# Will this change to a Trainium2 kernel pass its check?

The kernel runs 4 model parts in a row (aimv2, gmlpb, mamba370, rnnt) on the 8 cores of one Trainium2 chip. It is written with Tile and Bass and kept as a source tree under src/, which a build step joins into one file. The check builds it, runs it in the instruction-level simulator with the race detector on, and compares the outputs with a reference. The source before the change passes.

## The change

~~~diff
--- a/src/aimv2/front.py
+++ b/src/aimv2/front.py
@@ -126,5 +126,5 @@
             flips = [lambda sec, n=n, step=step: step(sec, self.s[n][:, 0:FREE], self.cs[n]) for n, step in enumerate(own)]
             self.rounds(SPLIT, ROWS + 2, Filler(flips))
 SPLIT = 8
-LAG = 3
+LAG = 2
 
--- a/src/common/stream.py
+++ b/src/common/stream.py
@@ -8,18 +8,39 @@
     def __init__(self, env):
         self.env = env
         self.sems = [env.tc.alloc_semaphore(f"load{n}") for n in range(RING)]
+        self.slots = [[env.tc.alloc_semaphore(f"piece{turn}{n}") for n in range(FLIGHT)] for turn in range(2)]
         self.count, self.gate = 0, None
     def hold(self, gate):
         self.gate = gate
+    def _begin(self, done):
+        section = self.env.tc.tile_critical(name=f"load{self.count}", done=done)
+        gate, self.count, self.gate = self.gate, self.count + 1, None
+        return section, gate
     def load(self, tile, *pairs):
-        env, sync, sem = self.env, self.env.nc.sync, self.sems[self.count % RING]
-        with env.tc.tile_critical(name=f"load{self.count}", done={(sem, 16 * len(pairs)): [tile]}):
-            if self.gate is not None:
-                sync.wait_ge(self.gate.sem, 1)
+        sync, sem = self.env.nc.sync, self.sems[self.count % RING]
+        section, gate = self._begin({(sem, 16 * len(pairs)): [tile]})
+        with section:
+            if gate is not None:
+                sync.wait_ge(gate.sem, 1)
             for out, in_ in pairs:
                 sync.dma_start(out=out, in_=in_).then_inc(sem, 16)
-        self.count, self.gate = self.count + 1, None
-        return tile
+    def load_gently(self, tile, pairs, flight=None):
+        sync, slots = self.env.nc.sync, self.slots[self.count % 2][: flight or FLIGHT]
+        counts = [len(range(n, len(pairs), len(slots))) for n in range(len(slots))]
+        section, gate = self._begin({(sem, 16 * n): [tile] for sem, n in zip(slots, counts) if n})
+        with section:
+            if gate is not None:
+                sync.wait_ge(gate.sem, 1)
+            for n, (out, in_) in enumerate(pairs):
+                sem, before = slots[n % len(slots)], n // len(slots)
+                if before:
+                    sync.wait_ge(sem, 16 * before)
+                sync.dma_start(out=out, in_=in_).then_inc(sem, 16)
+FLIGHT = 3
+def pieces(out, src, n):
+    k = out.shape[1]
+    edges = [k * i // n for i in range(n + 1)]
+    return [(out[:, lo:hi], src[:, lo:hi]) for lo, hi in zip(edges, edges[1:])]
 def tiles(ap, p=128):
     return ap.rearrange("(k p) m -> p k m", p=p)
 
--- a/src/gmlpb/weights.py
+++ b/src/gmlpb/weights.py
@@ -1,7 +1,7 @@
 from src.common import tokens
 from src.common.env import ALU, AXIS_X, BF16, F32
 from src.common.pe import flips, product
-from src.common.stream import tiles
+from src.common.stream import pieces, tiles
 from src.common.vectors import Columns, rows_of
 from src.gmlpb.config import DIM, FT, HALF, K, OWN, TOKENS, U, WIDE
 TILES = TOKENS // 128
@@ -17,7 +17,7 @@
     src = tiles(env.ins["gmlpb_w_in0"][:])
     if name == "out":
         w = env.keep("g.wout", [OWN, U, DIM], BF16)
-        env.stream.load(w, (w[:], tiles(env.ins["gmlpb_w_out0"][:], OWN)))
+        env.stream.load_gently(w, pieces(w[:], tiles(env.ins["gmlpb_w_out0"][:], OWN), 4))
     else:
         lo = {"side": HALF, "main": 0}[name]
         w = env.keep("g.w" + name, [128, K, HALF], BF16)
--- a/src/mamba370/weights.py
+++ b/src/mamba370/weights.py
@@ -1,7 +1,7 @@
 from concourse import bass
 from src.common.env import ACT, ALU, BF16, F32
 from src.common.pe import matmul
-from src.common.stream import tiles
+from src.common.stream import pieces, tiles
 from src.common.vectors import Columns, rows_of
 from src.mamba370.config import DIM, KJ, KO, OWN_HEADS, T, TAPS, UT, VAL, VT
 FOLDED = (("m.wu", "m.wue", UT * 128), ("m.wz", "m.wze", VAL), ("m.wdt", "m.wdte", OWN_HEADS))
@@ -38,7 +38,11 @@
 def load_out(env, half):
     n = KO // 2
     w = env.tile(f"m.wo{half}", [128, n, DIM], BF16)
-    env.stream.load(w, (w[:], tiles(env.ins["mamba370_w_o"][128 * n * half : 128 * n * (half + 1)])))
+    src = tiles(env.ins["mamba370_w_o"][128 * n * half : 128 * n * (half + 1)])
+    if half:
+        env.stream.load_gently(w, pieces(w[:], src, 8))
+    else:
+        env.stream.load(w, (w[:], src))
     env.kept.setdefault("m.wo", []).append(w)
 def diagonals(env):
     vec, table, ident = env["m.vec"], env["m.cols"], env["c.ident"]
--- a/src/rnnt/weights.py
+++ b/src/rnnt/weights.py
@@ -1,6 +1,6 @@
 from src.common.env import BF16
 from src.common.pe import flips
-from src.common.stream import tiles
+from src.common.stream import pieces, tiles
 from src.common.vectors import Columns, rows_of
 from src.rnnt.config import DIM, GATES, K, SEQS, U, UP
 BIAS = {"b_in": (0, GATES), "b_mup": (GATES, UP), "b_mdown": (GATES + UP, DIM), "b_o": (GATES + UP + DIM, DIM)}
@@ -23,5 +23,5 @@
     shapes = {"w_in": ("r.win", K, GATES), "w_back": ("r.wback", K, GATES), "w_o": ("r.wo", K, DIM), "w_mup": ("r.wup", K, UP), "w_mdown": ("r.wdown", U, DIM)}
     key, k, m = shapes[name]
     t = env.keep(key, [128, k, m], BF16)
-    env.stream.load(t, (t[:], tiles(env.ins["rnnt_" + name][:])))
+    env.stream.load_gently(t, pieces(t[:], tiles(env.ins["rnnt_" + name][:]), 8 if k > K else 4), 2 if name in ("w_mup", "w_mdown") else None)
 
--- a/src/schedule.py
+++ b/src/schedule.py
@@ -34,9 +34,9 @@
     norms.constants(env)
     consts.upper(env, 512)
     embed.columns(env)
-    loads.rows(env, 0, 4)
+    loads.rows(env, 0, 3)
     loads.qkv(env)
-    loads.rows(env, 4, 10)
+    loads.rows(env, 3, 10)
     loads.wo(env)
     loads.gate_up(env, 0, 0)
     loads.gate_up(env, 0, 1)
@@ -120,7 +120,7 @@
     for name in ("w_back", "w_in", "w_o"):
         rnnt_weights.load(env, name)
     gated.send(env["m.prod1"][:])
-    run_steps(env, "states", states + recur.opening(env) + mamba_weights.gain(env, 1), 3)
+    run_steps(env, "states", mamba_weights.gain(env, 1)[:5] + states + recur.opening(env), 3)
     arrived = Gate(env, "gated")
     leave.project(env, arrived)
     env.stream.hold(arrived)
~~~

## Review

The diff moves gain(env, 1)[:5] ahead of states in run_steps, replaces one-semaphore loads by load_gently with slot semaphores, and changes LAG and the loads.rows split. Read src/schedule.py around the changed hunk at line 120: in what order do sends, loads and run_steps stand there?

~~~text
$ cat -n src/schedule.py | sed -n '76,150p'
76	    taps, shift = mamba_weights.diagonals(env), gmlpb_weights.shift(env)
77	    second = Filler(sums[2:], [env["m.vec"].step], taps[:6], shift[:1], taps[6:10], shift[1:2], taps[10:14], shift[2:], taps[14:])
78	    back.hidden(env, env["a.chunks"], 12, 22, second)
79	    folds = Filler(mamba_weights.fold(env))
80	    for name in ("side", "main"):
81	        gmlpb_weights.load(env, name)
82	    mamba_weights.load_out(env, 0)
83	    back.down(env, 0, 2, folds)
84	    back.down(env, 2, 4, Filler())
85	    back.rows(env, 0, 0, 4, 0)
86	    inner.norm(env)
87	    back.down(env, 4, 6, Filler())
88	    inner.flip(env)
89	    back.down(env, 6, 8, Filler())
90	    inner.side(env)
91	    side.send(env["g.sent"][:].rearrange("p (s f) -> p s f", s=8))
92	    mixed = outer.exchange(env, 0)
93	    inner.main_half(env)
94	    run_steps(env, "small", folds.rest() + mamba_weights.small(env), 18)
95	    arrived = Gate(env, "side")
96	    outer.mix(env, 0, arrived)
97	    env.stream.hold(arrived)
98	    gmlpb_weights.load(env, "out")
99	    mixed.send(env["g.mixed0"][:])
100	    mixed = outer.exchange(env, 1)
101	    outer.mix(env, 1)
102	    mixed.send(env["g.mixed1"][:])
103	    rows = enter.exchange(env)
104	    run_steps(env, "gain", mamba_weights.gain(env, 0), 9)
105	    back.rows(env, 0, 4, 8, 0)
106	    back.rows(env, 1, 0, 8, 1)
107	    outer.project(env)
108	    states = rnnt_weights.vectors(env)
109	    enter.norm(env)
110	    rows.send(env["m.own"][:].rearrange("p k t -> p (k t)"))
111	    gated = mixer.exchange(env, 0)
112	    outer.rows(env)
113	    arrived = Gate(env, "rows")
114	    heads = core.first(env, arrived, 12)
115	    gated.send(env["m.prod0"][:])
116	    gated = mixer.exchange(env, 1)
117	    core.last(env, *heads)
118	    env.stream.hold(arrived)
119	    mamba_weights.load_out(env, 1)
120	    for name in ("w_back", "w_in", "w_o"):
121	        rnnt_weights.load(env, name)
122	    gated.send(env["m.prod1"][:])
123	    run_steps(env, "states", states + recur.opening(env) + mamba_weights.gain(env, 1), 3)
124	    arrived = Gate(env, "gated")
125	    leave.project(env, arrived)
126	    env.stream.hold(arrived)
127	    for name in ("w_mup", "w_mdown"):
128	        rnnt_weights.load(env, name)
129	    emit.store(env)
130	    Store(env, 1).send([(env["g.y"][:], 0, ("grid", "tail", "b"))])
131	    recur.run(env, Filler(leave.rest(env)))
132	    Store(env, 2).send([(env["m.y"][:], 0, ("grid", "tail"))])
133	    y3 = Store(env, 3)
134	    rnnt_head.head(env)
135	    y3.send([(env["r.y"][:], 0, ("grid",))])
136	def run_steps(env, name, steps, warming):
137	    with Section(env, name) as sec:
138	        for step in steps:
139	            step(sec)
140	        warm(env, sec, warming)
~~~

The order is load_out(env, 1) at line 119, three rnnt loads, gated.send, run_steps "states" at 123, then leave.project at 125 and leave.rest at 131. From gain and load_out in the diff: what do the steps of gain do, which tiles do they read and write, and how many steps are there?

~~~text
$ cat -n src/mamba370/weights.py | sed -n '26,90p'
26	    nc.gpsimd.memset(half[:], 1.0)
27	    nc.gpsimd.affine_select(out=half[:], in_=half[:], pattern=[[1, 128]], compare_op=ALU.is_ge, fill=0.0, base=0, channel_multiplier=-64)
28	    nc.gpsimd.affine_select(out=half[:], in_=half[:], pattern=[[-1, 128]], compare_op=ALU.is_ge, fill=0.0, base=63, channel_multiplier=64)
29	def load(env):
30	    ins, pid, cols = env.ins, env.pid, UT * 128
31	    wu = env.keep("m.wu", [128, 2 * KJ, cols], BF16)
32	    own = tiles(ins["mamba370_w_u"][:, bass.ds(pid * VAL, VAL)])
33	    env.stream.load(wu, (wu[:, :, 0:VAL], own), (wu[:, :, VAL:], tiles(ins["mamba370_w_u"][:, 2048:2304])))
34	    for key, name, n in (("m.wz", "w_z", VAL), ("m.wdt", "w_dt", OWN_HEADS)):
35	        w = env.keep(key, [128, 2 * KJ, n], BF16)
36	        env.stream.load(w, (w[:], tiles(ins["mamba370_" + name][:])))
37	    env.keep("m.conv", [128, UT, TAPS, 128], BF16)
38	def load_out(env, half):
39	    n = KO // 2
40	    w = env.tile(f"m.wo{half}", [128, n, DIM], BF16)
41	    env.stream.load(w, (w[:], tiles(env.ins["mamba370_w_o"][128 * n * half : 128 * n * (half + 1)])))
42	    env.kept.setdefault("m.wo", []).append(w)
43	def diagonals(env):
44	    vec, table, ident = env["m.vec"], env["m.cols"], env["c.ident"]
45	    half, out = env.keep("m.halfg", [128, 2 * KJ], F32), env["m.conv"]
46	    def halve(sec):
47	        sec.do("dve", [sec.cell(table)], [sec.cell(half)], "tensor_scalar", out=half[:], in0=vec["g_a"], scalar1=0.5, scalar2=None, op0=ALU.mult)
48	    def diagonal(sec, f, j):
49	        tap = vec[f"val{j}"][:, f : f + 1] if f < VT else vec[f"pg{j}"][:, f - VT : f - VT + 1]
50	        sec.do("dve", [sec.cell(ident), sec.cell(table)], [sec.part(out)], "tensor_scalar", out=out[:, f, j, :], in0=ident[:], scalar1=tap, scalar2=None, op0=ALU.mult)
51	    return [halve] + [lambda sec, f=f, j=j: diagonal(sec, f, j) for f in range(UT) for j in range(TAPS)]
52	def fold(env):
53	    table = env["m.cols"]
54	    tmps = [env.tile("m.wtmp", [128, UT * 128], F32) for _ in range(2)]
55	    outs = {dst: env.keep(dst, [128, KJ, n], BF16) for _, dst, n in FOLDED}
56	    def add(sec, src, dst, n, j):
57	        w, out, whole = env[src], outs[dst], tmps[j % 2]
58	        g, cg = (env["m.halfg"], sec.cell(env["m.halfg"])) if src == "m.wz" else (env["m.vec"]["g_a"], sec.cell(table))
59	        t = whole[:, 0:n]
60	        sec.do("dve", [sec.cell(w), cg], [sec.cell(whole)], "tensor_scalar", out=t, in0=w[:, KJ + j, :], scalar1=g[:, KJ + j : KJ + j + 1], scalar2=None, op0=ALU.mult)
61	        sec.do("dve", [sec.cell(w), sec.cell(whole)], [sec.part(out)], "scalar_tensor_tensor", out=out[:, j, :], in0=w[:, j, :], scalar=g[:, j : j + 1], in1=t, op0=ALU.mult, op1=ALU.add)
62	    return [lambda sec, a=a, b=b, n=n, j=j: add(sec, a, b, n, j) for a, b, n in FOLDED for j in range(KJ)]
63	def small(env):
64	    out, skips = env.keep("m.a", [128, OWN_HEADS], F32), env.keep("m.dskip", [128, VT, 128], BF16)
65	    raw, half, skip, ident = env["m.araw"], env["m.half"], env["m.skipr"], env["c.ident"]
66	    def step(sec):
67	        sec.do("act", [sec.cell(raw)], [sec.cell(out)], "activation", out=out[:], in_=raw[:], func=ACT.Exp)
68	        sec.do("dve", [], [sec.cell(out)], "tensor_scalar", out=out[:], in0=out[:], scalar1=-1.0, scalar2=None, op0=ALU.mult)
69	        ps, bank = env.banks[7], sec.bank(env.banks[7])
70	        sec.pe([sec.cell(half), sec.cell(skip)], [bank], [matmul(ps[:, 0:VT], half[:], skip[:], True, True)])
71	        for f in range(VT):
72	            sec.do("dve", [bank, sec.cell(ident)], [sec.cell(skips)], "tensor_scalar", out=skips[:, f, :], in0=ident[:], scalar1=ps[:, f : f + 1], scalar2=None, op0=ALU.mult)
73	    return [step]
74	def gain(env, half):
75	    table, g, n = env["m.cols"], env["m.vec"]["g_o"], KO // 2
76	    wo = env["m.wo"][half]
77	    def step(sec, k):
78	        col = g[:, n * half + k : n * half + k + 1]
79	        sec.do("dve", [sec.cell(table)], [sec.part(wo)], "tensor_scalar", out=wo[:, k, :], in0=wo[:, k, :], scalar1=col, scalar2=None, op0=ALU.mult)
80	    return [lambda sec, k=k: step(sec, k) for k in range(n)]
~~~

gain returns one step per k in range(n) with n = KO // 2, each scaling wo[:, k, :] in place on dve; the number is open until KO is read. Hazards now: steps lost by [:5], slot semaphores of load_gently reused, gate order. Grep KO and gain( over src: what is KO, and does another line run the remaining steps?

~~~text
$ grep -rnE '\bKO\b|\bKO,|gain\(|g_o|m\.wo\b|OWN_HEADS.*=|TOL|\bVAL\b.*=' src
src/schedule.py:104:    run_steps(env, "gain", mamba_weights.gain(env, 0), 9)
src/schedule.py:123:    run_steps(env, "states", states + recur.opening(env) + mamba_weights.gain(env, 1), 3)
src/mamba370/config.py:3:OWN_HEADS = HEADS // 8
src/mamba370/config.py:4:VAL = OWN_HEADS * HEAD
src/mamba370/config.py:9:KO = INNER // 128
src/mamba370/project.py:34:        out = ps[:, 0 : T * OWN_HEADS].rearrange("p (r h) -> p r h", r=T)
src/mamba370/project.py:42:        sec.do("dve", [c, sec.cell(a)], [sec.cell(self.adt)], "tensor_tensor", out=self.adt[:], in0=dt[:, 3], in1=a[:].unsqueeze(1).to_broadcast([128, T, OWN_HEADS]), op=ALU.mult)
src/mamba370/project.py:46:        out = ps[:, 0 : T * OWN_HEADS].rearrange("p (r h) -> p r h", r=T)
src/mamba370/plan.py:2:from src.mamba370.config import DIM, KJ, KO, OWN, OWN_HEADS, PACK, T, TAPS, TOKENS, UT, VAL, VT
src/mamba370/plan.py:13:    Buf("m.wo0", KO // 2 * DIM * 2, "a.down", "r.rec"),
src/mamba370/plan.py:14:    Buf("m.wo1", KO // 2 * DIM * 2, "g.out", "r.rec"),
src/mamba370/leave.py:5:from src.mamba370.config import DIM, INNER, KJ, KO, OWN
src/mamba370/leave.py:8:    wo, got, ps, n = env["m.wo"], env[f"m.got{f}"], env.banks[1 + j // KJ], KO // 2
src/mamba370/mixer.py:46:        sec.do("dve", [bank, sec.cell(self.dt)], [sec.cell(self.vdt)], "tensor_tensor", out=self.vdt[:], in0=ps[:].bitcast(BF16).rearrange("p (r h e) -> p r h e", r=T, h=OWN_HEADS), in1=dt, op=ALU.mult)
src/mamba370/weights.py:6:from src.mamba370.config import DIM, KJ, KO, OWN_HEADS, T, TAPS, UT, VAL, VT
src/mamba370/weights.py:11:    parts = [("g_a", rows_of(ins["mamba370_g_a"][:])), ("g_o", rows_of(ins["mamba370_g_o"][:]))]
src/mamba370/weights.py:13:        parts.append((f"val{j}", taps[j, bass.ds(pid * VAL, VAL)].rearrange("(n p) -> n p", p=128)))
src/mamba370/weights.py:24:    nc.gpsimd.affine_select(out=ident[:], in_=ident[:], pattern=[[-1, OWN_HEADS]], compare_op=ALU.not_equal, fill=1.0, base=0, channel_multiplier=1)
src/mamba370/weights.py:39:    n = KO // 2
src/mamba370/weights.py:40:    w = env.tile(f"m.wo{half}", [128, n, DIM], BF16)
src/mamba370/weights.py:42:    env.kept.setdefault("m.wo", []).append(w)
src/mamba370/weights.py:74:def gain(env, half):
src/mamba370/weights.py:75:    table, g, n = env["m.cols"], env["m.vec"]["g_o"], KO // 2
src/mamba370/weights.py:76:    wo = env["m.wo"][half]
~~~

Lines 104 and 123 of src/schedule.py are the calls of gain printed, KO is INNER // 128 at src/mamba370/config.py:9, and m.wo is read at src/mamba370/leave.py:8. Read leave.py: which k of wo does the projection use, is any gain applied there, and in what way is wo ordered after the load?

~~~text
$ cat -n src/mamba370/leave.py | sed -n '1,60p'
1	from src.common.env import ALU, BF16, F32
2	from src.common.norms import rstd_wide
3	from src.common.pe import flips, matmul
4	from src.common.section import Section
5	from src.mamba370.config import DIM, INNER, KJ, KO, OWN
6	NJ = DIM // 128
7	def tile(env, sec, j, f):
8	    wo, got, ps, n = env["m.wo"], env[f"m.got{f}"], env.banks[1 + j // KJ], KO // 2
9	    out = ps[:, OWN * (j % KJ) : OWN * (j % KJ + 1)]
10	    rows = [wo[(2 * r + f) // n][:, (2 * r + f) % n, 128 * j : 128 * (j + 1)] for r in range(8)]
11	    calls = [matmul(out, rows[r], got[:, r, :], j % KJ + f + r == 0, f == 1 and r == 7, check=False) for r in range(8)]
12	    sec.pe([sec.cell(got), *(sec.cell(w) for w in wo)], [sec.bank(ps)], calls)
13	def add(env, sec, half):
14	    rstd, x, y, ps = env["m.rstd"], env["g.yT"], env["m.yT"], env.banks[1 + half]
15	    t = env.tile("m.t", [128, KJ, OWN], F32)
16	    cols = ps[:, 0 : KJ * OWN].rearrange("p (j t) -> p j t", j=KJ)
17	    sec.do("dve", [sec.bank(ps), sec.cell(rstd)], [sec.cell(t)], "tensor_tensor", out=t[:], in0=cols, in1=rstd[:].unsqueeze(1).to_broadcast([128, KJ, OWN]), op=ALU.mult)
18	    sec.do("dve", [sec.cell(t), sec.cell(x)], [sec.cell(y)], "tensor_tensor", out=y[:, KJ * half : KJ * (half + 1), :], in0=t[:], in1=x[:, :, 0:OWN], op=ALU.add)
19	def project(env, gate):
20	    ones = env["c.ones"]
21	    env.keep("m.yT", [128, NJ, OWN], BF16)
22	    rstd = env.keep("m.rstd", [128, OWN], F32)
23	    with Section(env, "mleave") as sec:
24	        ps, bank = env.banks[0], sec.bank(env.banks[0])
25	        for f in range(2):
26	            got, sq = env[f"m.got{f}"], env.tile("m.sq", [128, 8, OWN], BF16)
27	            sec.do("dve", [sec.cell(got)], [sec.cell(sq)], "tensor_tensor", out=sq[:], in0=got[:], in1=got[:], op=ALU.mult)
28	            tile(env, sec, 0, f)
29	            sec.pe([sec.cell(sq), sec.cell(ones)], [bank], [matmul(ps[:, 0:OWN], ones[:], sq[:, r, :], f + r == 0, f == 1 and r == 7) for r in range(8)])
30	            if f:
31	                gate.open(sec, "pe")
32	                rstd_wide(env, sec, rstd[:], ps[:, 0:OWN], INNER, bank, sec.cell(rstd))
33	            for j in range(1, KJ):
34	                tile(env, sec, j, f)
35	        add(env, sec, 0)
36	def rest(env):
37	    y, ident, out = env["m.yT"], env["c.ident"], env.keep("m.y", [OWN, DIM], BF16)
38	    def rows(sec, half):
39	        ps, js = env.banks[1 + half], range(KJ * half, KJ * (half + 1))
40	        tr = ps[0:OWN].bitcast(BF16)[:, 0 : 128 * KJ].rearrange("p (j d) -> p j d", j=KJ)
41	        sec.pe([sec.cell(y), sec.cell(ident)], [sec.bank(ps)], flips([tr[:, j - js[0], :] for j in js], [y[:, j, :] for j in js], ident[:]))
42	        sec.do("act", [sec.bank(ps)], [sec.part(out)], "copy", out=out[:, 128 * js[0] : 128 * (js[0] + KJ)].rearrange("p (j d) -> p j d", j=KJ), in_=tr)
43	    halves = [lambda sec, j=j, f=f: tile(env, sec, j, f) for f in range(2) for j in range(KJ, NJ)]
44	    return [lambda sec: rows(sec, 0)] + halves + [lambda sec: add(env, sec, 1), lambda sec: rows(sec, 1)]
~~~

KO is INNER // 128 by the grep of src, with INNER itself not yet printed. Read src/mamba370/config.py, which the grep named at line 9: what value has INNER, and so how many steps does gain(env, 1) return against the five kept by the slice in the diff?

~~~text
$ cat -n src/mamba370/config.py | sed -n '1,25p'
1	TOKENS, HALF, DIM = 512, 512, 1024
2	HEADS, HEAD, STATE = 32, 64, 128
3	OWN_HEADS = HEADS // 8
4	VAL = OWN_HEADS * HEAD
5	VT = VAL // 128
6	UT = VT + 2
7	INNER = 2048
8	KJ = HALF // 128
9	KO = INNER // 128
10	T = TOKENS // 128
11	TAPS = 4
12	OWN = 64
13	PACK = TOKENS + sum(TOKENS - 128 * (r + 1) for r in range(T - 1))
~~~

The slots of load_gently in the diff are named in the done argument of tile_critical, and sync waits on counts 16 * before that assume zero at the section's start. Where in lib/concourse is tile_critical defined, and which lines handle done and the clearing of its semaphores?

~~~text
$ grep -rnE 'def tile_critical|\bdone\b.*(sem|Sem)|def alloc_semaphore|sem_clear|clear_sem' lib/concourse
(library or docs, not printed)
~~~

The diff sets LAG from 3 to 2 below the rounds call in src/aimv2/front.py, and no printed line shows its use yet. Read the tail of front.py: what does LAG delay, and which tile could be read before its writer with the smaller lag?

~~~text
$ cat -n src/aimv2/front.py | sed -n '66,130p'
66	        self.evacuate(which, g, ps, cps, e)
67	    def thirds(self):
68	        third = lambda n, g: self.s[n][:, FREE * g : FREE * (g + 1)]
69	        keys = [(third(0, 0), self.cs[0]), (third(0, 1), self.cs[0]), (third(0, 2), self.cs2[0])]
70	        return keys, (third(1, 0), self.cs[1]), [(third(1, 1), self.cs[1]), (third(1, 2), self.cs2[1]), (third(1, 0), self.cs[1])]
71	    def emit_embed(self):
72	        with Section(self.env, "embed") as self.sec:
73	            self.cells(self.sec)
74	            keys, queries, values = self.thirds()
75	            self.warm()
76	            for i in range(3):
77	                self.square(i)
78	            self.scale(0)
79	            for i in range(ROWS):
80	                if i + 1 < ROWS:
81	                    self.scale(i + 1)
82	                self.flip(i)
83	                if i + 3 < ROWS:
84	                    self.square(i + 3)
85	                self.keep(i)
86	                if i == LAG - 1:
87	                    self.fold()
88	                if i >= LAG:
89	                    self.embed(i - LAG, keys, queries, values)
90	            for i in range(ROWS - LAG, ROWS - 2):
91	                self.embed(i, keys, queries, values)
92	            for i in (ROWS - 2, ROWS - 1):
93	                self.project(1, i, *keys[2])
94	            for g, e in enumerate(("act", "dve", "act")):
95	                self.evacuate(1, g, *keys[g], e)
96	    def embed(self, i, keys, queries, values):
97	        self.project(1, i, *keys[i // 4])
98	        if i < 4:
99	            self.project(0, i, *queries)
100	        self.project(2, i, *values[i // 4])
101	        if i == 3:
102	            self.evacuate(0, 0, *queries, "act")
103	            self.evacuate(2, 0, *values[0], "dve")
104	    def emit(self, filler):
105	        with Section(self.env, "front") as self.sec:
106	            self.cells(self.sec)
107	            _, _, values = self.thirds()
108	            self.scores(0)
109	            self.evacuate(2, 1, *values[1], "act")
110	            for i in (ROWS - 2, ROWS - 1):
111	                self.project(2, i, *values[2])
112	            self.evacuate(2, 2, *values[2], "act")
113	            self.top(0)
114	            self.scores(1)
115	            self.exp(0)
116	            self.group(0, 1, self.t[1], self.ct[1], "act")
117	            self.top(1)
118	            self.exp(1)
119	            self.divide(0)
120	            self.scores(2)
121	            self.group(0, 2, self.t[0], self.ct[0], "dve")
122	            self.rounds(0, SPLIT, filler)
123	    def emit_rest(self, own):
124	        with Section(self.env, "front2") as self.sec:
125	            Attend.cells(self, self.sec)
126	            flips = [lambda sec, n=n, step=step: step(sec, self.s[n][:, 0:FREE], self.cs[n]) for n, step in enumerate(own)]
127	            self.rounds(SPLIT, ROWS + 2, Filler(flips))
128	SPLIT = 8
129	LAG = 3
~~~

Whether the loss is visible in the outputs stays open; the grep put tile_critical at lib/concourse/tile_rust.pyi line 849; front.py lines 80-91 show LAG setting when fold and embed are issued, with rows 0 to ROWS-3 embedded either way. What does tile_critical do with done, several semaphores for one tile, and reuse or clearing?

~~~text
$ cat -n lib/concourse/tile_rust.pyi | sed -n '846,915p'
(library or docs, not printed)
~~~

Of tile_critical those lines show the signature alone: done maps pairs of semaphore and count to lists of AP, with nothing on clearing or on reuse, so that hazard stays open. Does a page in docs/ state what a tile_critical does to its semaphores at the boundary, and what done with several semaphores means?

~~~text
$ grep -rnE 'tile_critical|done=|`done`' docs
(library or docs, not printed)
~~~

The grep pointed to docs/trainium-docs/programming-models/02-tile.md lines 135-160: line 147 takes a tile with more than one key as done once each of its values is reached, and counts values from the section's entry, so that one semaphore may serve more than one section. Is the wait_ge inside the body in load_gently also rebased, and may the next section on the same slot begin early?

~~~text
$ cat -n docs/trainium-docs/programming-models/02-tile.md | sed -n '118,172p'
(library or docs, not printed)
~~~

Lines 147 and 157 answer for semaphores listed in done with true values (line 168): until the context closes, a wait_ge of the body with a constant value is shifted by what the semaphore had reached when the section began, and an increment from the same core is held back while the section before it is short of its count. This closes slot reuse and the wait at 16 * before. Grep src for the loads of rows and qkv, RING, LAG, and widths U and K: where are they, and can a piece be empty?

~~~text
$ grep -rnE 'def (rows|qkv|wo|fold)\(|\bRING\b|\bLAG\b|stream\.load|^(U|K|OWN|DIM|WIDE|GATES|UP|FT)\b.*=|import loads|^ROWS|, ROWS.* =' src
src/aimv2/config.py:2:K = DIM // 128
src/aimv2/config.py:3:ROWS = TOKENS // 128
src/aimv2/front.py:43:    def fold(self):
src/aimv2/front.py:86:                if i == LAG - 1:
src/aimv2/front.py:88:                if i >= LAG:
src/aimv2/front.py:89:                    self.embed(i - LAG, keys, queries, values)
src/aimv2/front.py:90:            for i in range(ROWS - LAG, ROWS - 2):
src/aimv2/front.py:129:LAG = 3
src/aimv2/weights.py:4:WIDE = 512
src/aimv2/weights.py:8:def rows(env, first, last):
src/aimv2/weights.py:12:        env.stream.load(xs[i], (xs[i][:], env.ins["aimv2_x"][128 * i : 128 * (i + 1), :]))
src/aimv2/weights.py:13:def qkv(env):
src/aimv2/weights.py:15:    env.stream.load(w, *((w[:, n], env.ins["aimv2_w_" + name][:].rearrange("(p k) m -> p k m", k=K)) for n, name in ((1, "k"), (0, "q"), (2, "v"))))
src/aimv2/weights.py:16:def wo(env):
src/aimv2/weights.py:18:    env.stream.load(w, (w[:], tiles(env.ins["aimv2_w_o"][:])))
src/aimv2/weights.py:22:    env.stream.load(t, (t[:], tiles(env.ins["aimv2_w_" + name][:, lo:hi])))
src/aimv2/weights.py:27:    env.stream.load(w, (w[:], tiles(env.ins["aimv2_w_down"][:])[:, lo:hi]))
src/aimv2/back.py:95:def rows(env, which, first, last, bank):
src/common/tokens.py:6:OWN = A + B + C
src/common/stream.py:1:RING = 12
src/common/stream.py:10:        self.sems = [env.tc.alloc_semaphore(f"load{n}") for n in range(RING)]
src/common/stream.py:15:        env, sync, sem = self.env, self.env.nc.sync, self.sems[self.count % RING]
src/gmlpb/config.py:2:K = DIM // 128
src/gmlpb/config.py:3:OWN = 96
src/gmlpb/config.py:5:FT = FEAT // OWN
src/gmlpb/config.py:6:U = HALF // OWN
src/gmlpb/weights.py:20:        env.stream.load(w, (w[:], tiles(env.ins["gmlpb_w_out0"][:], OWN)))
src/gmlpb/weights.py:24:        env.stream.load(w, (w[:], src[:, :, lo : lo + HALF]))
src/gmlpb/weights.py:28:    env.stream.load(raw, (raw[:], tiles(w[:])))
src/gmlpb/outer.py:39:def rows(env):
src/mamba370/config.py:12:OWN = 64
src/mamba370/leave.py:38:    def rows(sec, half):
src/mamba370/weights.py:33:    env.stream.load(wu, (wu[:, :, 0:VAL], own), (wu[:, :, VAL:], tiles(ins["mamba370_w_u"][:, 2048:2304])))
src/mamba370/weights.py:36:        env.stream.load(w, (w[:], tiles(ins["mamba370_" + name][:])))
src/mamba370/weights.py:41:    env.stream.load(w, (w[:], tiles(env.ins["mamba370_w_o"][128 * n * half : 128 * n * (half + 1)])))
src/mamba370/weights.py:52:def fold(env):
src/rnnt/config.py:1:DIM, GATES, UP = 512, 1536, 2048
src/rnnt/config.py:3:ROWS = STEPS * SEQS
src/rnnt/config.py:4:K = DIM // 128
src/rnnt/config.py:6:U = UP // 128
(43 lines in all)
~~~

A piece holds at least one chunk for rnnt and m.wo1: rnnt K is 512 // 128 = 4 and U is 2048 // 128 = 16; gmlpb U is HALF // 96, HALF unprinted. The rows loads are at src/aimv2/weights.py:8-12, their split left open. What do fold, flip, keep and project in front.py wait on?

~~~text
$ cat -n src/aimv2/front.py | sed -n '8,66p'
8	WARM = 40
9	class Front(Attend):
10	    def __init__(self, env):
11	        super().__init__(env)
12	        self.h = env.keep("a.h", [128, K, TOKENS], BF16)
13	        self.w, self.x = env["a.wqkv"], env["a.x"]
14	        self.xn = [env.tile("a.xn", [128, DIM], BF16) for _ in range(3)]
15	        self.junk = env.tile("a.junk", [128, DIM], BF16)
16	        self.ss = env.tile("a.ss1", [128, ROWS], F32)
17	        self.rstd = env.tile("a.rstd1", [128, ROWS], F32)
18	    def cells(self, sec):
19	        super().cells(sec)
20	        c = sec.part
21	        self.cx = [c(x) for x in self.x]
22	        self.cxn = [c(t) for t in self.xn]
23	        self.cjunk = c(self.junk)
24	        self.css, self.crstd = [c(self.ss) for _ in range(ROWS)], [c(self.rstd) for _ in range(ROWS)]
25	        self.ch = [c(self.h) for _ in range(ROWS)]
26	        self.cws = sec.parts(self.w, K)
27	    def warm(self):
28	        ones, ps = self.env["c.ones"], self.t[1][:, 0:128]
29	        self.sec.pe([self.sec.cell(ones)], [self.ct[1]], [matmul(ps, ones[:], ones[:], True, True) for _ in range(WARM)])
30	    def square(self, i):
31	        ss, rstd = self.ss[:, i : i + 1], self.rstd[:, i : i + 1]
32	        self.sec.do("act", [self.cx[i]], [self.cjunk, self.css[i]], "activation", out=self.junk[:], in_=self.x[i][:], func=ACT.Square, scale=1.0 / 32, accum_out=ss)
33	        rstd_column(self.env, self.sec, rstd, ss, self.css[i], self.crstd[i])
34	    def scale(self, i):
35	        self.sec.do("dve", [self.cx[i], self.crstd[i]], [self.cxn[i % 3]], "tensor_scalar",
36	                    out=self.xn[i % 3][:], in0=self.x[i][:], scalar1=self.rstd[:, i : i + 1], scalar2=None, op0=ALU.mult)
37	    def flip(self, i):
38	        xn, tr = self.xn[i % 3], self.t[i % 2][:].bitcast(BF16).rearrange("p (k t) -> p k t", k=K)
39	        self.sec.pe([self.cxn[i % 3], self.cid], [self.ct[i % 2]], flips([tr[:, k, :] for k in range(K)], [xn[:, k::K] for k in range(K)], self.env["c.ident"][:]))
40	    def keep(self, i):
41	        tr = self.t[i % 2][:].bitcast(BF16).rearrange("p (k t) -> p k t", k=K)
42	        self.sec.do("dve", [self.ct[i % 2]], [self.ch[i]], "tensor_copy", out=self.h[:, :, 128 * i : 128 * (i + 1)], in_=tr)
43	    def fold(self):
44	        g = self.env["a.ga"]
45	        for k in range(K):
46	            self.sec.do("dve", [self.sec.cell(g)], [self.cws[k]], "tensor_scalar", out=self.w[:, :, k, :], in0=self.w[:, :, k, :], scalar1=g[:, k : k + 1], scalar2=None, op0=ALU.mult)
47	    def project(self, which, i, ps, cps):
48	        b = i % 4
49	        out, h, w = ps[:, 128 * b : 128 * (b + 1)], self.h[:, :, 128 * i : 128 * (i + 1)], self.w[:, which]
50	        pairs = [(h[:, k, :], w[:, k, :]) if which == 2 else (w[:, k, :], h[:, k, :]) for k in range(K)]
51	        self.sec.pe([*self.cws, self.ch[i]], [cps], product(out, pairs))
52	    def evacuate(self, which, g, ps, cps, e):
53	        at, n = FREE * g, WIDTHS[g]
54	        ps = ps[:, 0:n]
55	        if which == 2:
56	            self.copy(e, [cps], [self.cv[g]], self.v[:, 4 * g : 4 * g + n // 128, :], ps.rearrange("p (b e) -> p b e", e=128))
57	        elif which == 1:
58	            self.copy(e, [cps], [self.ck[g]], self.k[:, at : at + n], ps)
59	        elif e == "act":
60	            self.sec.do(e, [cps], [self.cq[g]], "mul", out=self.q[:, at : at + n], in_=ps, mul=SCALE)
61	        else:
62	            self.sec.do(e, [cps], [self.cq[g]], "tensor_scalar", out=self.q[:, at : at + n], in0=ps, scalar1=SCALE, scalar2=None, op0=ALU.mult)
63	    def group(self, which, g, ps, cps, e):
64	        for i in range(4 * g, 4 * g + WIDTHS[g] // 128):
65	            self.project(which, i, ps, cps)
66	        self.evacuate(which, g, ps, cps, e)
~~~

Those lines show fold writing self.w on dve through self.cws, and project reading self.cws and self.ch[i]; fold at LAG - 1 still precedes the first embed at LAG, which closes the LAG order by the listed cells. The rows split, memory and the size of g_o stay open. Is the loss of three gain steps what the check reports?

## Verdict

1. The change slices gain(env, 1) to [:5] and puts it first in the "states" section (src/schedule.py:123), splits loads into pieces, and alters LAG and the rows split.
2. Gain: src/mamba370/config.py:7-9 gives KO = 2048 // 128 = 16, so src/mamba370/weights.py:75-80 yields 16 // 2 = 8 steps. Steps 5, 6 and 7 vanish; the grep over src shows calls of gain only at schedule.py:104 and 123. src/mamba370/leave.py:10-11 multiplies all 8 chunks of m.wo1, those three without g_o. rstd at leave.py:17 is no substitute, being one factor per token. Waits stay whole: the load lists the tile, and the matmul reads its cell.
3. Slot semaphores: by docs 02-tile.md:147 and 157, for semaphores listed in done with true values (line 168), values and body waits with constant values count from the section's entry until the context closes, and an increment from the same core is held back while the section before it is short of its count. A tile with more than one key needs each value reached. load_gently lists each slot it uses at 16 per piece, so sharing is closed.
4. LAG: front.py:86-89 puts fold at i = 1 and the first embed at i = 2. For LAG 2 the loop at line 90 is empty, and rows 0 to ROWS-3 are still embedded. project reads cws and ch, as front.py:51 shows.
5. Open: the bodies of the rows loads (src/aimv2/weights.py:8-12), the placement of memory, whether dve stalls behind the m.wo1 load, gmlpb HALF, and the values of g_o and the tolerance. These weigh less: likely g_o differs from one, so the output m.y is wrong.

Forecast: wrong values.

## The check

~~~text
tile_stack_aimv2_gmlpb_mamba370_rnnt.py: 41 modules, 1923 lines
Relative error of output 0 in the simulator: 3.250e-03
Relative error of output 1 in the simulator: 5.164e-03
Relative error of output 2 in the simulator: 2.761e-02
Relative error of output 3 in the simulator: 3.097e-02
E   AssertionError: relative error 2.761419e-02 > 2e-2 in output 2
E   assert 0.02761418542513681 < 0.02
1 failed
~~~

## Finding the cause

The check reports 2.761e-02 against 2e-2 in output 2, so the three lost gains are visible, and output 3 stands at 3.097e-02. Is m.y or m.yT, made in leave.py, an input of the rnnt part, so that one cause can serve both outputs?

~~~text
$ grep -rnE '"m\.y(T)?"|mamba_weights\.gain' src
src/schedule.py:104:    run_steps(env, "gain", mamba_weights.gain(env, 0), 9)
src/schedule.py:123:    run_steps(env, "states", mamba_weights.gain(env, 1)[:5] + states + recur.opening(env), 3)
src/schedule.py:132:    Store(env, 2).send([(env["m.y"][:], 0, ("grid", "tail"))])
src/mamba370/plan.py:47:    Buf("m.yT", DIM // 128 * OWN * 2, "m.out", "r.head"),
src/mamba370/plan.py:48:    Buf("m.y", DIM * 2, "r.rec", "end"),
src/mamba370/leave.py:14:    rstd, x, y, ps = env["m.rstd"], env["g.yT"], env["m.yT"], env.banks[1 + half]
src/mamba370/leave.py:21:    env.keep("m.yT", [128, NJ, OWN], BF16)
src/mamba370/leave.py:37:    y, ident, out = env["m.yT"], env["c.ident"], env.keep("m.y", [OWN, DIM], BF16)
src/rnnt/recur.py:15:        self.env, self.x = env, env["m.yT"]
src/rnnt/head.py:12:    bias, ones, y2, ident = env["r.bias"], env["c.ones"], env["m.yT"], env["c.ident"]
~~~

The grep answers yes: src/rnnt/recur.py:15 and src/rnnt/head.py:12 take m.yT, which leave.py:14-18 writes, so an error in output 2 can carry into output 3. The patch restores the three missing gain steps and keeps the new place of gain ahead of states. Do all four errors then lie within bounds?

The assertion names output 2, relative error 2.761e-02 against 2e-2. Line 123 of src/schedule.py takes mamba_weights.gain(env, 1)[:5]. In src/mamba370/weights.py:74-80 gain returns n = KO // 2 steps, and src/mamba370/config.py:7-9 gives KO = 2048 // 128 = 16, so n = 8. Steps k = 5, 6 and 7 are never run, and line 104 covers half 0 instead. tile() in src/mamba370/leave.py:10-11 multiplies those three chunks of m.wo1 without their factor g_o, which makes m.yT and m.y wrong. src/rnnt/recur.py:15 and src/rnnt/head.py:12 read m.yT, so the larger error of output 3 likely comes from the same loss. The slice in the change set this off; moving the steps ahead of states likely did not.

~~~diff
--- a/src/schedule.py
+++ b/src/schedule.py
@@ -120,7 +120,7 @@
     for name in ("w_back", "w_in", "w_o"):
         rnnt_weights.load(env, name)
     gated.send(env["m.prod1"][:])
-    run_steps(env, "states", mamba_weights.gain(env, 1)[:5] + states + recur.opening(env), 3)
+    run_steps(env, "states", mamba_weights.gain(env, 1) + states + recur.opening(env), 3)
     arrived = Gate(env, "gated")
     leave.project(env, arrived)
     env.stream.hold(arrived)
~~~

The check likely passes: with all eight steps run, output 2 should fall clearly below 2e-2, and output 3 should fall with it because it is computed from m.yT. Outputs 0 and 1 should stay at 3.250e-03 and 5.164e-03, since the patch touches only the scaling of m.wo1.

~~~text
tile_stack_aimv2_gmlpb_mamba370_rnnt.py: 41 modules, 1923 lines
Relative error of output 0 in the simulator: 3.250e-03
Relative error of output 1 in the simulator: 5.164e-03
Relative error of output 2 in the simulator: 6.909e-03
Relative error of output 3 in the simulator: 8.131e-03
1 passed
~~~

## Why

In src/schedule.py the change passed gain(env, 1)[:5] to run_steps "states". KO is 2048 // 128 = 16, so gain in src/mamba370/weights.py returns 8 steps, and the slice dropped those for k = 5, 6 and 7. tile() in src/mamba370/leave.py still multiplied all 8 chunks of m.wo1, three of them without their factor g_o. The run failed on output 2, at 2.761e-02 against 2e-2. With the slice alone removed, output 2 came to 6.909e-03, output 3, whose rnnt code takes m.yT, fell from 3.097e-02 to 8.131e-03, and the check passed. The runs do not isolate the share of each dropped step.

In this kernel the check passed with all eight gain steps for m.wo1 in "states", behind the other steps before the change and ahead of them in the last run, and failed with five.

Read before the verdict: src/schedule.py:76-150, src/mamba370/weights.py:26-90, src/mamba370/leave.py:1-60, src/mamba370/config.py:1-25, src/aimv2/front.py:66-130, lib/concourse/tile_rust.pyi:846-915, docs/trainium-docs/programming-models/02-tile.md:118-172, src/aimv2/front.py:8-66.
